# Will this change to a Trainium2 kernel pass its check?

The kernel runs 3 model parts in a row (glmedge, zamba, falcon3) on the 8 cores of one Trainium2 chip. It is written with Tile and Bass and kept as a source tree under src/, which a build step joins into one file. The check builds it, runs it in the instruction-level simulator with the race detector on, and compares the outputs with a reference. The source before the change passes.

## The change

~~~diff
--- a/src/common/sems.py
+++ b/src/common/sems.py
@@ -8,7 +8,7 @@
     oproj_pe oproj_dve oproj_act ss_pe ss_dve
     ffn_pe ffn_dve ffn_act down_pe down_dve down_act add_pe x2_dve x2_act
     zc_dve zc_act zp_pe zu_dve zn_dve dt_pe dt_dve dt_act run_pe run_dve run_tp run_act
-    cv_pe cv_act cv_dve lk_pe lk_act vd_pe vd_dve z_pe z_dve z_act
+    cv_pe cv_act cv_dve lk_pe lk_act vd_pe vd_dve z_pe zs_dve z_dve z_act
     fd_pe fd_act fd_dve mx_pe gt_dve gt_act zo_pe zo_dve zo_act za_pe x3_dve
     kt_pe kt_dve kt_act fx_dve fx_act fx_pool fx_pe x3_here fin_here
     out_pe out_act y_sent yo_done sent told
--- a/src/common/vectors.py
+++ b/src/common/vectors.py
@@ -14,7 +14,7 @@
         k.sp.dma_start(out=tile[:], in_=k.ins["glmedge_" + name].rearrange("(b p) i -> p b i", p=128)).then_inc(k.s.angles, 16)
 def load(k):
     t, ins = k.t, k.ins
-    put = lambda out, source: k.pool.dma_start(out=out, in_=source).then_inc(k.s.small, 16)
+    put = lambda out, source: k.sp.dma_start(out=out, in_=source).then_inc(k.s.small, 16)
     put(t.xown[:], ins["glmedge_x"].rearrange("(b p) d -> p b d", p=128)[:, :, bass.ds(k.pid * 256, 256)])
     for row, n, name in ((GM, 2, "glmedge_g_m"), (ZA, 2, "zamba_g_a"), (GO, 4, "zamba_g_o"), (FA, 2, "falcon3_g_a")):
         put(t.rows[row:row + n, :], ins[name].rearrange("(m p) -> m p", p=128))
--- a/src/falcon3/final.py
+++ b/src/falcon3/final.py
@@ -10,7 +10,7 @@
     a, b = (t.fsum[:, i, :].rearrange("p (h n i) -> p n h i", h=2, n=16) for i in range(2))
     k.dve.tensor_tensor(out=t.fy[:], in0=a, in1=b, op=OP.add).then_inc(s.fx_dve, 1)
     k.pe.wait_ge(s.fx_dve, 25)
-    k.pe.wait_ge(s.z_dve, 6)
+    k.pe.wait_ge(s.z_dve, 3)
     k.pe.wait_ge(s.fd_act, 12)
     for j, bank in enumerate(BANKS):
         ps = k.bank[bank].bitcast(BF16)
--- a/src/falcon3/loads.py
+++ b/src/falcon3/loads.py
@@ -1,4 +1,4 @@
-from src.common import exchange, stream
+from src.common import stream
 from src.falcon3 import plan
 def _cache(k, slots, name, free):
     out = []
@@ -8,7 +8,6 @@
         out.append((slot, free[i], [(to[:, a:a + 4, :], of[:, a:a + 4, :]) for a in (0, 4)]))
     return out
 def keys(k):
-    k.sp.wait_ge(k.s.recv[exchange.X2][2], 16)
     return _cache(k, plan.K, "k_past", (None, (k.s.down_pe, 12)))
 def loads(k):
     s, w = k.s, lambda name: k.ins["falcon3_" + name].rearrange("(k p) c -> p k c", p=128)
--- a/src/glmedge/down.py
+++ b/src/glmedge/down.py
@@ -1,15 +1,19 @@
 from src.common import exchange, norm, outputs, partial, stream, vectors
 from src.common.types import AF, OP
-from src.glmedge import plan
+from src.glmedge import ffn, plan
 def project(k, b, span):
     t, s = k.t, k.s
     if (b, span[0]) == (0, 0):
         for i in range(3):
             k.pe.wait_ge(s.full[plan.WD[i]], plan.FULL_WD[i])
-        k.pe.wait_ge(s.ffn_dve, 21)
+        k.pe.wait_ge(s.att_pt, 3)
+        k.pe.wait_ge(s.att_mix, 3)
+        k.pe.wait_ge(s.ss_dve, 2)
+    if span[0] == 0:
+        k.pe.wait_ge(s.ffn_dve, ffn.READY[b])
     weights = lambda j: stream.view(k, plan.WD[j // 2], 2, 2048)[:, j % 2, :]
     features = [t.hid[:, j, b * 128:(b + 1) * 128] for j in range(6)]
-    partial.groups(k, b, b, span, (0, 1, 2, 3), weights, features, (s.down_pe, s.down_act, s.down_dve))
+    partial.groups(k, b, b, span, (0, 1, 2), weights, features, (s.down_pe, s.down_act, s.down_dve))
     if span[-1] == 3:
         k.pool.wait_ge(s.down_act, 2 * b + 2)
         k.pool.wait_ge(s.down_dve, 2 * b + 2)
@@ -17,7 +21,7 @@
 def add(k, b):
     t, s, cols, ps = k.t, k.s, slice(b * 128, (b + 1) * 128), k.bank[6 + b % 2]
     k.pe.wait_ge(s.recv[exchange.PART][b], 16)
-    k.pe.wait_ge(s.ffn_dve, 17)
+    k.pe.wait_ge(s.ffn_dve, 17 if b else 14)
     if b == 2:
         k.pe.wait_ge(s.ss_dve, 4)
     partial.add(k, exchange.PART, b, ps[:, 0:256]).then_inc(s.add_pe, 1)
--- a/src/glmedge/ffn.py
+++ b/src/glmedge/ffn.py
@@ -1,12 +1,9 @@
 from src.common import exchange, matmul, norm, stream
 from src.common.types import AF, OP
 from src.glmedge import plan
-BLOCK_BANKS = (4, 6, 7)
-BANKS = {2: (0, 1), 3: (2, 3), 4: (4, 6), 5: (0, 1)}
-def _x(k, c, b):
-    return exchange.place(k, exchange.X1, b)[:, c // 2, c % 2 * 128:c % 2 * 128 + 128]
-def _weights(k, up, j):
-    return stream.area(k, plan.WGU[j // 3], 3, 2, 16, 384)[:, up, :, j % 3 * 128:j % 3 * 128 + 128]
+STEPS = ((0, 0), (1, 0), (0, 1), (1, 1), (2, 0), (2, 1))
+READY = (9, 12, 18)
+BANKS = ((4, 6), (7, 3))
 def statistics(k, b):
     k.act.preload_act_table_set(norm.TABLE)
     k.act.wait_ge(k.s.recv[exchange.X1][b], 16)
@@ -14,54 +11,35 @@
 def spread(k, b):
     k.pe.wait_ge(k.s.own_act, 2)
     norm.spread(k, 3 + b, 5, 3 * b + 9)
-def project_block(k, b):
-    s = k.s
-    if b == 0:
+def project(k, f):
+    s, (b, half) = k.s, STEPS[f]
+    if f in (0, 2):
         for up in range(2):
-            k.pe.wait_ge(s.full[plan.WGU[0] + up], 32)
+            k.pe.wait_ge(s.full[plan.WGU[half] + up], 32)
+    if f == 0:
         k.pe.wait_ge(s.att_act, 6)
-    k.pe.wait_ge(s.recv[exchange.X1][b], 16)
-    for up in range(2):
-        for j in range(2):
-            w = _weights(k, up, j)
-            pairs = [(w[:, c, :], _x(k, c, b)) for c in range(16)]
-            last = matmul.run(k, k.bank[BLOCK_BANKS[b]][:, (2 * up + j) * 128:(2 * up + j + 1) * 128], pairs)
-    last.then_inc(s.ffn_pe, 1)
-def project(k, j):
-    s = k.s
-    if j == 2:
-        k.pe.wait_ge(s.att_mix, 3)
-    elif j == 3:
+    elif f == 1:
         k.pe.wait_ge(s.ss_dve, 3)
     else:
-        k.pe.wait_ge(s.ffn_dve, {4: 5, 5: 11}[j])
+        k.pe.wait_ge(s.ffn_dve, 3 * f - 4)
+    k.pe.wait_ge(s.recv[exchange.X1][b], 16)
+    x, w = exchange.place(k, exchange.X1, b), stream.area(k, plan.WGU[half], 3, 2, 16, 384)
     for up in range(2):
-        if j == 3:
-            k.pe.wait_ge(s.full[plan.WGU[1] + up], 32)
-        w, ps = _weights(k, up, j), k.bank[BANKS[j][up]]
-        for b in range(3):
-            last = matmul.run(k, ps[:, b * 128:(b + 1) * 128], [(w[:, c, :], _x(k, c, b)) for c in range(16)])
+        for j in range(3):
+            pairs = [(w[:, up, c, j * 128:(j + 1) * 128], x[:, c // 2, c % 2 * 128:c % 2 * 128 + 128]) for c in range(16)]
+            last = matmul.run(k, k.bank[BANKS[f % 2][up]][:, j * 128:(j + 1) * 128], pairs)
         last.then_inc(s.ffn_pe, 1)
-def _finish(k, step, silu, gs, us, out):
-    k.act.wait_ge(k.s.ffn_dve, 3 * step + 1)
-    k.act.activation(silu, gs, AF.Silu).then_inc(k.s.ffn_act, 1)
-    k.dve.wait_ge(k.s.ffn_act, step + 1)
-    k.dve.wait_ge(k.s.ffn_dve, 3 * step + 2)
-    k.dve.tensor_tensor(out=out, in0=silu, in1=us, op=OP.mult).then_inc(k.s.ffn_dve, 1)
-def activate_block(k, b):
-    t, s, i, ps = k.t, k.s, b % 2, k.bank[BLOCK_BANKS[b]]
-    pair = lambda a: a.rearrange("p (j t) -> p j t", j=2)
-    bc = t.bc[:, 3 + b, :].unsqueeze(1).to_broadcast([128, 2, 128])
+def activate(k, f):
+    t, s, i, (b, half) = k.t, k.s, f % 2, STEPS[f]
+    three = lambda a: a.rearrange("p (j t) -> p j t", j=3)
+    bc = t.bc[:, 3 + b, :].unsqueeze(1).to_broadcast([128, 3, 128])
     k.dve.wait_ge(s.bc_act, 4 + b)
-    k.dve.wait_ge(s.ffn_pe, b + 1)
     for up, to in ((0, t.gs), (1, t.us)):
-        k.dve.tensor_tensor(out=pair(to[:, i, 0:256]), in0=pair(ps[:, up * 256:up * 256 + 256]), in1=bc, op=OP.mult).then_inc(s.ffn_dve, 1)
-    _finish(k, b, pair(t.silu[:, i, 0:256]), pair(t.gs[:, i, 0:256]), pair(t.us[:, i, 0:256]), t.hid[:, 0:2, b * 128:(b + 1) * 128])
-def activate(k, j):
-    t, s, i, step = k.t, k.s, (j + 1) % 2, j + 1
-    rows = t.bc[:, 3:6, :].rearrange("p b t -> p (b t)")
-    for up, to in ((0, t.gs), (1, t.us)):
-        k.dve.wait_ge(s.ffn_pe, 2 * j + up)
-        k.dve.tensor_tensor(out=to[:, i], in0=k.bank[BANKS[j][up]][:, 0:384], in1=rows, op=OP.mult).then_inc(s.ffn_dve, 1)
-    _finish(k, step, t.silu[:, i], t.gs[:, i], t.us[:, i], t.hid[:, j, :])
+        k.dve.wait_ge(s.ffn_pe, 2 * f + up + 1)
+        k.dve.tensor_tensor(out=three(to[:, i]), in0=three(k.bank[BANKS[i][up]][:, 0:384]), in1=bc, op=OP.mult).then_inc(s.ffn_dve, 1)
+    k.act.wait_ge(s.ffn_dve, 3 * f + 1)
+    k.act.activation(t.silu[:, i], t.gs[:, i], AF.Silu).then_inc(s.ffn_act, 1)
+    k.dve.wait_ge(s.ffn_act, f + 1)
+    k.dve.wait_ge(s.ffn_dve, 3 * f + 2)
+    k.dve.tensor_tensor(out=t.hid[:, 3 * half:3 * half + 3, b * 128:(b + 1) * 128], in0=three(t.silu[:, i]), in1=three(t.us[:, i]), op=OP.mult).then_inc(s.ffn_dve, 1)
 
--- a/src/glmedge/qkv.py
+++ b/src/glmedge/qkv.py
@@ -1,22 +1,23 @@
 from src.common import consts, matmul, stream
 from src.common.types import AF, OP
 from src.glmedge import plan
-def project(k, b, part):
+def project(k, b, i):
     t, s, ps = k.t, k.s, k.bank[2 + b % 2]
     kv, q = stream.view(k, plan.WKV, 2, 16, 128), stream.view(k, plan.WQ, 16, 256)
-    x = t.xg[:, :, b * 128:(b + 1) * 128]
-    if part == 0:
+    x, out = t.xg[:, :, b * 128:(b + 1) * 128], ps[:, i * 128:(i + 1) * 128]
+    if i == 0:
         if b == 0:
             k.pe.wait_ge(s.full[plan.WKV], 32)
-            k.pe.wait_ge(s.full[plan.WQ], 32)
         elif b == 2:
             k.pe.wait_ge(s.v_act, 1)
         k.pe.wait_ge(s.prep_dve, 4 * b + 4)
-        for i, w in enumerate((kv[:, 0], q[:, :, 0:128])):
-            matmul.run(k, ps[:, i * 128:(i + 1) * 128], [(w[:, c, :], x[:, c, :]) for c in range(16)])
+    elif (i, b) == (1, 0):
+        k.pe.wait_ge(s.full[plan.WQ], 32)
+    if i < 3:
+        w = kv[:, 0] if i == 0 else q[:, :, i * 128 - 128:i * 128]
+        matmul.run(k, out, [(w[:, c, :], x[:, c, :]) for c in range(16)])
         return
-    matmul.run(k, ps[:, 256:384], [(q[:, c, 128:256], x[:, c, :]) for c in range(16)])
-    matmul.run(k, ps[:, 384:512], [(x[:, c, :], kv[:, 1, c, :]) for c in range(16)]).then_inc(s.qkv_pe, 1)
+    matmul.run(k, out, [(x[:, c, :], kv[:, 1, c, :]) for c in range(16)]).then_inc(s.qkv_pe, 1)
     k.act.wait_ge(s.qkv_pe, b + 1)
     if b == 2:
         k.act.wait_ge(s.qkv_dve, 3)
--- a/src/schedule.py
+++ b/src/schedule.py
@@ -15,9 +15,10 @@
     for b in range(3):
         prep.fetch(k, b)
     vectors.angles(k)
-    for layer_loads in (loads.first, loads.early, vectors.steps, loads.late, zloads.early, floads.keys, floads.loads, floads.last):
+    stream.emit(k, loads.first(k))
+    vectors.load(k)
+    for layer_loads in (loads.early, vectors.steps, loads.late, zloads.early, zloads.last, floads.keys, floads.loads, floads.last):
         stream.emit(k, layer_loads(k))
-    vectors.load(k)
     k.act.preload_act_table_set(norm.TABLE)
     consts.emit(k)
     prep.gain(k)
@@ -31,30 +32,34 @@
     norm.spread(k, 0, 5, 6, 3)
     prep.scale_tables(k)
     prep.warm(k, 40)
-    qkv.project(k, 0, 0)
-    qkv.project(k, 0, 1)
+    for i in range(4):
+        qkv.project(k, 0, i)
     qkv.values(k, 0)
     qkv.project(k, 1, 0)
     qkv.rotate(k, 0)
     qkv.project(k, 1, 1)
-    qkv.values(k, 1)
+    qkv.project(k, 1, 2)
     attention.scores(k, 0)
     attention.exponents(k, 0)
     attention.divide(k, 0)
-    prep.own(k)
+    qkv.project(k, 1, 3)
+    qkv.values(k, 1)
     qkv.project(k, 2, 0)
     qkv.rotate(k, 1)
     attention.transpose(k, 0)
     qkv.project(k, 2, 1)
+    attention.mix(k, 0)
+    qkv.project(k, 2, 2)
     attention.scores(k, 1)
-    attention.mix(k, 0)
     attention.exponents(k, 1)
+    attention.divide(k, 1)
+    qkv.project(k, 2, 3)
+    qkv.values(k, 2)
+    attention.transpose(k, 1)
     qkv.rotate(k, 2)
-    qkv.values(k, 2)
-    attention.divide(k, 1)
+    attention.mix(k, 1)
+    prep.own(k)
     attention.scores(k, 2)
-    attention.transpose(k, 1)
-    attention.mix(k, 1)
     attention.exponents(k, 2)
     attention.divide(k, 2)
     oproj.project(k, 0)
@@ -62,60 +67,70 @@
     attention.mix(k, 2)
     oproj.residual(k, 0)
     oproj.project(k, 1)
+    oproj.hand_over(k, 0)
     oproj.residual(k, 1)
-    oproj.hand_over(k, 0)
     oproj.project(k, 2)
+    oproj.hand_over(k, 1)
     oproj.residual(k, 2)
-    oproj.hand_over(k, 1)
+    ffn.statistics(k, 0)
+    ffn.project(k, 0)
     oproj.hand_over(k, 2)
     oproj.tell(k)
-    ffn.statistics(k, 0)
-    ffn.project_block(k, 0)
     ffn.spread(k, 0)
-    ffn.activate_block(k, 0)
+    ffn.activate(k, 0)
     for b in (1, 2):
         ffn.statistics(k, b)
-        ffn.project_block(k, b)
+        ffn.project(k, b)
         ffn.spread(k, b)
-        ffn.activate_block(k, b)
-    for j in range(2, 6):
-        ffn.project(k, j)
-        ffn.activate(k, j)
+        ffn.activate(k, b)
+    ffn.project(k, 3)
+    ffn.activate(k, 3)
+    down.project(k, 0, FRONT + REAR)
+    ffn.project(k, 4)
+    ffn.activate(k, 4)
+    down.project(k, 1, FRONT)
+    down.add(k, 0)
+    down.project(k, 1, REAR)
+    ffn.project(k, 5)
+    down.hand_over(k, 0)
+    ffn.activate(k, 5)
     zprep.emit(k)
-    down.project(k, 0, FRONT + REAR)
-    down.project(k, 1, FRONT + REAR)
-    down.add(k, 0)
     down.project(k, 2, FRONT)
-    down.hand_over(k, 0)
+    down.add(k, 1)
     down.project(k, 2, REAR)
-    down.add(k, 1)
+    down.hand_over(k, 1)
 def zamba_front(k):
     project.statistics(k, 0)
-    project.project(k, 0, 0)
-    down.hand_over(k, 1)
-    project.project(k, 0, 1)
+    for part in range(2):
+        project.project(k, 0, part)
     dt.project(k, 0)
+    project.spread(k, 0)
+    project.scale(k, 0)
+    project.gate(k, 0, 0)
     down.add(k, 2)
     down.tell(k)
-    project.spread(k, 0)
-    project.scale(k, 0)
-    project.statistics(k, 1)
-    project.project(k, 1, 0)
+    project.gate(k, 0, 1)
     down.hand_over(k, 2)
     for b in range(2):
         down.store(k, b)
-    project.project(k, 1, 1)
+    project.statistics(k, 1)
+    for part in range(2):
+        project.project(k, 1, part)
     dt.project(k, 1)
     project.spread(k, 1)
     project.scale(k, 1)
     zprep.factors(k)
+    project.gate_scale(k, 0)
+    for part in range(2):
+        project.gate(k, 1, part)
     project.statistics(k, 2)
-    project.project(k, 2, 0)
-    project.project(k, 2, 1)
+    for part in range(2):
+        project.project(k, 2, part)
     dt.project(k, 2)
     dt.softplus(k)
     project.spread(k, 2)
     project.scale(k, 2)
+    project.gate_scale(k, 1)
     down.store(k, 2)
     dt.run(k)
     for i in range(4):
@@ -124,8 +139,6 @@
     for i in range(4, 6):
         conv.convolve(k, i)
     link.products(k)
-    for part in range(2):
-        project.gate(k, 0, part)
     for r in range(3):
         link.values(k, r)
 def zamba_back(k):
@@ -134,7 +147,6 @@
         scan.fade(k, 0, g, 0)
         turn(g)
     project.gate_silu(k, 0)
-    project.gate(k, 1, 0)
     scan.mix(k, 0, 0)
     scan.mix(k, 0, 1)
     gate.emit(k, 0)
@@ -151,13 +163,13 @@
     turn(5, 6)
     scan.fade(k, 1, 1, 1)
     turn(7, 8)
-    project.gate(k, 1, 1)
+    project.gate(k, 2, 0)
     project.gate_silu(k, 1)
     scan.mix(k, 1, 0)
     scan.mix(k, 1, 1)
     gate.emit(k, 1)
-    for part in range(2):
-        project.gate(k, 2, part)
+    project.gate(k, 2, 1)
+    project.gate_scale(k, 2)
     project.gate_silu(k, 2)
     zoproj.add(k, 0)
     turn(9, 10)
--- a/src/zamba/conv.py
+++ b/src/zamba/conv.py
@@ -3,6 +3,8 @@
     t, s = k.t, k.s
     k.pe.wait_ge(s.zu_dve, 6)
     k.pe.wait_ge(s.ss_dve, 6)
+    if i == 1:
+        k.pe.wait_ge(s.zs_dve, 2)
     if i < 2:
         q = slice(64 * i, 64 * i + 64)
         ps = k.bank[6 + i][0:64, 0:384]
--- a/src/zamba/dt.py
+++ b/src/zamba/dt.py
@@ -3,7 +3,7 @@
 def project(k, b):
     s = k.s
     if b == 0:
-        k.pe.wait_ge(s.ffn_dve, 16)
+        k.pe.wait_ge(s.ffn_dve, 17)
         k.pe.wait_ge(s.steps, 16)
     x = exchange.place(k, exchange.X2, b)
     pairs = [(x[:, c // 2, c % 2 * 128:c % 2 * 128 + 128], k.t.wdt[:, c, :]) for c in range(16)]
--- a/src/zamba/gate.py
+++ b/src/zamba/gate.py
@@ -12,7 +12,7 @@
     k.dve.wait_ge(s.gt_dve, 4 * b + 1)
     k.dve.tensor_tensor(out=t.ga[:], in0=k.bank[4][:], in1=t.skipv[:], op=OP.add).then_inc(s.gt_dve, 1)
     k.dve.wait_ge(s.gt_dve, 4 * b + 2)
-    k.dve.wait_ge(s.z_dve, 2 * b + 2)
+    k.dve.wait_ge(s.z_dve, b + 1)
     k.dve.wait_ge(s.gt_act, b)
     k.dve.tensor_tensor(out=t.gg[:], in0=t.ga[:], in1=t.sz[:, b % 2, :], op=OP.mult).then_inc(s.gt_dve, 1)
     k.dve.wait_ge(s.gt_dve, 4 * b + 3)
--- a/src/zamba/loads.py
+++ b/src/zamba/loads.py
@@ -1,5 +1,5 @@
 import concourse.bass as bass
-from src.common import stream
+from src.common import exchange, stream
 from src.zamba import plan
 def _halves(k, slots, of, free):
     out = []
@@ -12,11 +12,14 @@
     u, pair = k.ins["zamba_w_u"].rearrange("(k p) c -> p k c", p=128), k.pid // 2
     to = stream.view(k, plan.PG, 16, 128)
     out = [(plan.PG, (s.oproj_pe, 3), [(to[:, :, 64 * i:64 * i + 64], u[:, :, bass.ds(pair * 64 + c, 64)]) for i, c in enumerate((4096, 4352))])]
-    out += _halves(k, plan.V, u[:, :, bass.ds(k.pid * 512, 512)], ((s.qkv_pe, 3), (s.ffn_pe, 5)))
+    out += _halves(k, plan.V, u[:, :, bass.ds(k.pid * 512, 512)], ((s.qkv_pe, 3), (s.ffn_pe, 10)))
     out += _halves(k, plan.Z, k.ins["zamba_w_z"].rearrange("(k p) c -> p k c", p=128), (None, None))
-    of = k.ins["zamba_w_o"].rearrange("(j p) c -> p j c", p=128)
+    return out
+def last(k):
+    k.sp.wait_ge(k.s.recv[exchange.X2][2], 16)
+    of, out = k.ins["zamba_w_o"].rearrange("(j p) c -> p j c", p=128), []
     for i, slot in enumerate(plan.O):
         to = stream.view(k, slot, 2, 2048)
-        out.append((slot, (s.ffn_pe, 11), [(to[:, j], of[:, 2 * i + j]) for j in range(2)]))
+        out.append((slot, None, [(to[:, j], of[:, 2 * i + j]) for j in range(2)]))
     return out
 
--- a/src/zamba/plan.py
+++ b/src/zamba/plan.py
@@ -1,6 +1,7 @@
 from src.common.types import BF16, F32
 PLAN = [
-    ("diag", "scratch", 0, [128, 5, 4, 128], BF16), ("zs", "scratch", 0, [128, 512], F32), ("sz", "scratch", 2048, [128, 2, 512], BF16),
+    ("diag", "scratch", 0, [128, 5, 4, 128], BF16), ("sz", "scratch", 2048, [128, 2, 512], BF16),
+    ("zs", "gather", 20576, [128, 2, 512], BF16),
     ("skipv", "scratch", 4096, [128, 512], BF16),
     ("u", "scratch", 5120, [128, 5, 388], BF16), ("pz", "scratch", 5120, [128, 4, 512], BF16),
     ("uT", "scratch", 9216, [128, 4, 384], BF16), ("pg", "scratch", 12288, [64, 2, 384], BF16), ("link", "scratch", 13824, [128, 3, 384], BF16),
--- a/src/zamba/prep.py
+++ b/src/zamba/prep.py
@@ -4,7 +4,7 @@
 def emit(k):
     t, s = k.t, k.s
     made = lambda i: i.then_inc(s.zc_dve, 1)
-    k.dve.wait_ge(s.ffn_dve, 21)
+    k.dve.wait_ge(s.ffn_dve, 18)
     k.dve.wait_ge(s.own_act, 2)
     for b in range(5):
         for j in range(4):
--- a/src/zamba/project.py
+++ b/src/zamba/project.py
@@ -43,25 +43,32 @@
         if b == 0:
             for i in range(2):
                 k.pe.wait_ge(s.full[plan.Z[i]], plan.FULL_Z[i])
-            k.pe.wait_ge(s.cv_dve, 3)
-        else:
-            k.pe.wait_ge(s.z_dve, 2 * b - 1)
+        k.pe.wait_ge(s.x2_dve, 4)
+        k.pe.wait_ge(s.ss_dve, 5)
+        k.pe.wait_ge(s.zs_dve, b)
+        if b == 2:
+            k.pe.wait_ge(s.lk_act, 3)
     for j in (2 * part, 2 * part + 1):
-        last = matmul.run(k, k.bank[0][:, j * 128:(j + 1) * 128], [(_weights(k, plan.Z, c, slice(j * 128, j * 128 + 128)), _x(k, c, b)) for c in range(16)])
+        last = matmul.run(k, k.bank[7][:, j * 128:(j + 1) * 128], [(_weights(k, plan.Z, c, slice(j * 128, j * 128 + 128)), _x(k, c, b)) for c in range(16)])
     if part:
         last.then_inc(s.z_pe, 1)
+def gate_scale(k, b):
+    t, s = k.t, k.s
+    k.dve.wait_ge(s.z_pe, b + 1)
+    k.dve.wait_ge(s.x2_dve, 9)
+    if b == 2:
+        k.dve.wait_ge(s.z_dve, 1)
+    k.dve.tensor_tensor(out=t.zs[:, b % 2, :].rearrange("p (j t) -> p j t", j=4), in0=k.bank[7].rearrange("p (j t) -> p j t", j=4),
+                        in1=t.bc[:, b, :].unsqueeze(1).to_broadcast([128, 4, 128]), op=OP.mult).then_inc(s.zs_dve, 1)
 def gate_silu(k, b):
     t, s = k.t, k.s
-    k.dve.wait_ge(s.z_pe, b + 1)
-    k.dve.wait_ge(s.z_dve, 2 * b)
+    k.act.wait_ge(s.zs_dve, b + 1)
+    k.act.wait_ge(s.cv_dve, 6)
+    k.act.wait_ge(s.z_dve, b)
+    k.act.activation(t.th[:], t.zs[:, b % 2, :], AF.Tanh, scale=0.5).then_inc(s.z_act, 1)
+    k.dve.wait_ge(s.z_act, b + 1)
     k.dve.wait_ge(s.cv_pe, 6)
-    k.dve.tensor_tensor(out=t.zs[:].rearrange("p (j t) -> p j t", j=4), in0=k.bank[0][:].rearrange("p (j t) -> p j t", j=4),
-                        in1=t.bc[:, b, :].unsqueeze(1).to_broadcast([128, 4, 128]), op=OP.mult).then_inc(s.z_dve, 1)
-    k.act.wait_ge(s.z_dve, 2 * b + 1)
-    k.act.wait_ge(s.cv_dve, 6)
-    k.act.activation(t.th[:], t.zs[:], AF.Tanh, scale=0.5).then_inc(s.z_act, 1)
-    k.dve.wait_ge(s.z_act, b + 1)
     if b == 2:
         k.dve.wait_ge(s.gt_dve, 3)
-    k.dve.scalar_tensor_tensor(out=t.sz[:, b % 2, :], in0=t.th[:], scalar=1.0, in1=t.zs[:], op0=OP.add, op1=OP.mult).then_inc(s.z_dve, 1)
+    k.dve.scalar_tensor_tensor(out=t.sz[:, b % 2, :], in0=t.th[:], scalar=1.0, in1=t.zs[:, b % 2, :], op0=OP.add, op1=OP.mult).then_inc(s.z_dve, 1)
 
~~~

## Review

The diff moves zs to the gather region at byte 20576 and gives gate projections bank 7. Which tiles are placed in gather and scratch, with what offsets, and by which plan files?

~~~text
$ grep -rnE '"(gather|scratch)"|gather' src
src/common/norm.py:7:def gathered(k, n, parts, width, eps):
src/common/arena.py:16:    "const": (CONST, STATE), "state": (STATE, MESSAGE), "message": (MESSAGE, GATHER), "gather": (GATHER, WEIGHTS),
src/common/arena.py:17:    "weights": (WEIGHTS, KEYS), "keys": (KEYS, SCRATCH), "scratch": (SCRATCH, END),
src/common/stream.py:6:    ("late", "gather", exchange.SPARE, [128, SLOT_BYTES // 2], BF16),
src/common/util.py:4:from concourse.kernels.custom_comms.mesh import tile_mesh_allgather_device, tile_mesh_alltoall_device
src/common/util.py:43:    def gather(self, every, mine):
src/common/util.py:45:        tile_mesh_allgather_device(self.tc, every, mine, "R p c -> S p R c", replica_groups=GROUPS)
src/common/util.py:77:        self.gather(every[:], mine[:].rearrange("p b c -> p (b c)"))
src/common/exchange.py:10:    ("g_mix", "gather", 0, [128, 3, 8, 256], BF16), ("g_x2", "gather", 0, [128, 3, 8, 258], BF16),
src/common/exchange.py:11:    ("g_x1", "gather", 12384, [128, 3, 8, 258], BF16), ("g_part", "gather", 24768, [128, 3, 8, 258], BF16),
src/zamba/layer.py:53:        env.gather(xA[:], msg[:])
src/zamba/layer.py:136:        env.gather(gA[:], msg2[:])
src/zamba/project.py:28:    norm.gathered(k, 6 + b, exchange.sums(k, exchange.X2, b), 2048, k.t.eps5)
src/zamba/plan.py:3:    ("diag", "scratch", 0, [128, 5, 4, 128], BF16), ("zs", "scratch", 0, [128, 512], F32), ("sz", "scratch", 2048, [128, 2, 512], BF16),
src/zamba/plan.py:4:    ("skipv", "scratch", 4096, [128, 512], BF16),
src/zamba/plan.py:5:    ("u", "scratch", 5120, [128, 5, 388], BF16), ("pz", "scratch", 5120, [128, 4, 512], BF16),
src/zamba/plan.py:6:    ("uT", "scratch", 9216, [128, 4, 384], BF16), ("pg", "scratch", 12288, [64, 2, 384], BF16), ("link", "scratch", 13824, [128, 3, 384], BF16),
src/zamba/plan.py:7:    ("vd", "scratch", 16128, [128, 3, 512], BF16), ("ez", "scratch", 19200, [128, 2, 512], BF16),
src/zamba/oproj.py:25:    norm.gathered(k, 9 + b, exchange.sums(k, exchange.ZPART, b), 4096, t.eps5)
src/glmedge/layer.py:103:        env.gather(mixA[:], mixT[:].rearrange("p h t -> p (h t)"))
src/glmedge/layer.py:123:        env.gather(x1A[:], msg[:])
src/glmedge/layer.py:144:        env.gather(hidA[:], hid[:].rearrange("p j t -> p (j t)"))
src/glmedge/plan.py:4:    ("x", "gather", 12384, [128, 3, 2048], BF16), ("xg", "gather", 24768, [128, 16, 384], BF16),
src/glmedge/plan.py:9:    ("cosT", "scratch", 0, [128, 384], F32), ("sinT", "scratch", 1536, [128, 384], F32), ("raw", "scratch", 3072, [128, 2, 3, 128], BF16),
src/glmedge/plan.py:10:    ("ra", "scratch", 5632, [128, 3, 128], F32), ("rb", "scratch", 7168, [128, 3, 128], F32), ("rot", "scratch", 8704, [128, 3, 384], BF16),
src/glmedge/plan.py:11:    ("v", "scratch", 11008, [128, 3, 128], BF16),
src/glmedge/plan.py:12:    ("gs", "scratch", 0, [128, 2, 384], F32), ("us", "scratch", 3072, [128, 2, 384], F32), ("silu", "scratch", 6144, [128, 2, 384], F32),
src/glmedge/plan.py:13:    ("sq", "scratch", 11776, [128, 2, 2, 128], BF16),
src/glmedge/ffn.py:13:    norm.gathered(k, 3 + b, exchange.sums(k, exchange.X1, b), 2048, k.t.eps6)
src/falcon3/layer.py:100:        env.gather(every[:], part[:])
~~~

The grep placed g_x1 at gather 12384 and g_part at 24768, and a region called late at exchange.SPARE from src/common/stream.py:6. What is SPARE, and which regions do exchange messages cover?

~~~text
$ cat -n src/common/exchange.py | sed -n '1,80p'
1	from src.common.types import BF16, F32, GROUPS, I32
2	MIX, X1, PART, X2, ZPART = range(5)
3	KIND = ("mix", "x1", "part", "x2", "zpart")
4	TO_EACH = (False, False, True, False, True)
5	WIDTH = (256, 258, 258, 258, 258)
6	BYTES = 3 * 3 * 8 * 258 * 2
7	SPARE = 12384
8	CREDITS = 2
9	PLAN = [
10	    ("g_mix", "gather", 0, [128, 3, 8, 256], BF16), ("g_x2", "gather", 0, [128, 3, 8, 258], BF16),
11	    ("g_x1", "gather", 12384, [128, 3, 8, 258], BF16), ("g_part", "gather", 24768, [128, 3, 8, 258], BF16),
12	    ("m_mix", "message", 0, [128, 3, 256], BF16), ("m_x1", "message", 1536, [128, 3, 258], BF16),
13	    ("m_x2", "message", 3104, [128, 3, 258], BF16), ("m_part", "message", 4672, [128, 2, 8, 258], BF16),
14	]
15	def place(k, kind, b):
16	    return (k.t.g_mix, k.t.g_x1, k.t.g_part, k.t.g_x2, k.t.g_part)[kind][:, b]
17	def sums(k, kind, b):
18	    return place(k, kind, b)[:, :, 256:258].bitcast(F32).rearrange("p r o -> p (r o)")
19	def send(k, kind, b, message, sent, first=False):
20	    to = place(k, kind, b)[:, :, 0:message.shape[-1]].bitcast(I32)
21	    way = dict(rearrange="R p S c -> S p R c") if TO_EACH[kind] else dict(repeat="R p c -> S p R c")
22	    k.pool.remote_dma_broadcast_einops(to, message.bitcast(I32), remote_sem=k.s.recv[kind][b], local_sem=sent, bir_kernel_barrier=GROUPS if first else None, **way)
23	def tell(k, c, kind):
24	    k.pool.remote_sem_update_broadcast(k.s.credit[c], k.s.told, release=[place(k, kind, b) for b in range(3)])
~~~

The grep of gather left open who fills the slots of the late region. What are the slot numbers and sizes in the stream module?

~~~text
$ grep -rnE . src/common/stream.py
1:from src.common import exchange
2:from src.common.types import BF16
3:SLOTS, SLOT_BYTES, LATE = 12, 8192, 11
4:PLAN = [
5:    ("weights", "weights", 0, [128, LATE, SLOT_BYTES // 2], BF16),
6:    ("late", "gather", exchange.SPARE, [128, SLOT_BYTES // 2], BF16),
7:]
8:def view(k, slot, *dims):
9:    flat = k.t.weights[:, slot, :] if slot < LATE else k.t.late[:]
10:    n = 1
11:    for d in dims:
12:        n *= d
13:    names = " ".join(f"d{j}" for j in range(len(dims)))
14:    return flat[:, 0:n].rearrange(f"p ({names}) -> p {names}", **{f"d{j}": d for j, d in enumerate(dims)})
15:def area(k, slot, count, *dims):
16:    flat = k.t.weights[:, slot:slot + count, :].rearrange("p s c -> p (s c)")
17:    names = " ".join(f"d{j}" for j in range(len(dims)))
18:    return flat.rearrange(f"p ({names}) -> p {names}", **{f"d{j}": d for j, d in enumerate(dims)})
19:def emit(k, loads):
20:    for slot, free, parts in loads:
21:        if free is not None:
22:            k.sp.wait_ge(*free)
23:        assert len(parts) == 2
24:        for out, source in parts:
25:            k.sp.dma_start(out=out, in_=source).then_inc(k.s.full[slot], 16)
~~~

Still open is which tiles the layers place and which slots the layers use. What do the lines of the falcon3 plan file, with names of slots and tile offsets, show?

~~~text
$ grep -rnE '^[A-Z_, ]+ = |^    \("|^def ' src/falcon3/plan.py
2:SCALE = 0.0625
4:PLAN = [
5:    ("kT", "keys", 0, [128, 16, 2, 258], BF16), ("qm", "keys", 16512, [128, 2, 544], BF16), ("yo", "keys", 0, [32, 2048], BF16),
6:    ("m_x3", "message", 16000, [128, 8, 96], BF16), ("xr", "message", 14464, [128, 8, 96], BF16),
7:    ("fin", "weights", S4, [128, 8, 256], BF16),
8:    ("sx", "weights", S5, [128, 2, 32], BF16), ("fsq", "weights", S5 + 128, [128, 2, 32], BF16), ("fss", "weights", S5 + 256, [128, 16], F32),
9:    ("frs", "weights", S5 + 320, [128, 16], F32), ("fa", "weights", S5 + 384, [128, 8, 16], F32), ("ft", "weights", S5 + 896, [128, 2, 3, 16], F32),
10:    ("fp", "weights", S5 + 1280, [32, 258], BF16), ("fpT", "weights", S5 + 1824, [128, 2, 32], BF16), ("fpb", "weights", S5 + 1952, [128, 32], F32),
11:    ("fnew", "weights", S5 + 2080, [128, 2, 16, 2], F32), ("fmT", "weights", S5 + 2336, [128, 2, 16, 2], BF16), ("fstat", "weights", S5 + 2464, [32, 4], F32),
12:    ("part", "weights", S5 + 2496, [128, 256], BF16), ("fsum", "keys", 4096, [128, 2, 512], F32), ("fy", "keys", 8192, [128, 16, 2, 16], BF16),
14:K, V, Q, WK, WV, O = (8, 9), (3, 2), (10, 0), 11, 1, (8, 9)
15:FULL_K, FULL_V, FULL_Q, FULL_WK, FULL_WV, FULL_O = (32, 64), (96, 96), (64, 96), 32, 96, (64, 96)
~~~

Late spans gather bytes 12384 to 20576, so zs begins where late ends and lies inside g_x1. K is slots 8 and 9, WK is 11. Which slots does glmedge use?

~~~text
$ grep -rnE '^[A-Z_0-9, ]+ = .|^    \("|\bFRONT\b|\bREAR\b' src/glmedge
src/glmedge/plan.py:2:SCALE = 0.088388348
src/glmedge/plan.py:3:PLAN = [
src/glmedge/plan.py:4:    ("x", "gather", 12384, [128, 3, 2048], BF16), ("xg", "gather", 24768, [128, 16, 384], BF16),
src/glmedge/plan.py:5:    ("xT", "state", 0, [128, 2, 384], BF16), ("xTg", "state", 1536, [128, 2, 384], F32), ("x1", "state", 4608, [128, 2, 384], F32),
src/glmedge/plan.py:6:    ("x2", "state", 7680, [128, 2, 384], BF16), ("hid", "message", 12928, [128, 6, 384], BF16),
src/glmedge/plan.py:7:    ("p", "keys", 0, [128, 6, 384], BF16), ("pT", "keys", 4608, [128, 2, 3, 384], BF16), ("junk", "keys", 9216, [128, 2048], BF16),
src/glmedge/plan.py:8:    ("cosd", "keys", 13312, [128, 3, 128], BF16), ("sind", "keys", 14080, [128, 3, 128], BF16), ("stat", "keys", 14848, [128, 4, 6], F32),
src/glmedge/plan.py:9:    ("cosT", "scratch", 0, [128, 384], F32), ("sinT", "scratch", 1536, [128, 384], F32), ("raw", "scratch", 3072, [128, 2, 3, 128], BF16),
src/glmedge/plan.py:10:    ("ra", "scratch", 5632, [128, 3, 128], F32), ("rb", "scratch", 7168, [128, 3, 128], F32), ("rot", "scratch", 8704, [128, 3, 384], BF16),
src/glmedge/plan.py:11:    ("v", "scratch", 11008, [128, 3, 128], BF16),
src/glmedge/plan.py:12:    ("gs", "scratch", 0, [128, 2, 384], F32), ("us", "scratch", 3072, [128, 2, 384], F32), ("silu", "scratch", 6144, [128, 2, 384], F32),
src/glmedge/plan.py:13:    ("sq", "scratch", 11776, [128, 2, 2, 128], BF16),
src/glmedge/plan.py:15:WKV, WQ, WO, WGU, WD = 0, 1, 2, (3, 6), (9, 10, 0)
src/glmedge/plan.py:16:FULL_WD = (32, 32, 64)
src/glmedge/ffn.py:4:BLOCK_BANKS = (4, 6, 7)
src/glmedge/ffn.py:5:BANKS = {2: (0, 1), 3: (2, 3), 4: (4, 6), 5: (0, 1)}
~~~

The waits of the load streams are still open. Which loads of falcon3 fill which slots, and after which semaphores?

~~~text
$ grep -rnE '^(def|[A-Z_0-9, ]+ =)|out|return|wait|to =|append' src/falcon3/loads.py
3:def _cache(k, slots, name, free):
4:    out = []
7:        to = stream.view(k, slot, 8, 512)
8:        out.append((slot, free[i], [(to[:, a:a + 4, :], of[:, a:a + 4, :]) for a in (0, 4)]))
9:    return out
10:def keys(k):
11:    k.sp.wait_ge(k.s.recv[exchange.X2][2], 16)
12:    return _cache(k, plan.K, "k_past", (None, (k.s.down_pe, 12)))
13:def loads(k):
15:    out, used = [], (s.zp_pe, 3)
17:        to = stream.view(k, slot, 8, 512)
18:        out.append((slot, None, [(to[:, a:a + 4, :], w("w_q")[:, 8 * i + a:8 * i + a + 4, :]) for a in (0, 4)]))
20:        to = stream.view(k, slot, 16, 256)
21:        out.append((slot, free, [(to[:, a:a + 8, :], w(name)[:, a:a + 8, :]) for a in (0, 8)]))
22:    return out + _cache(k, plan.V, "v_past", (None, None))
23:def last(k):
24:    out, w = [], k.ins["falcon3_w_o"].rearrange("(k p) c -> p k c", p=128)
26:        to = stream.view(k, slot, 2, 2048)
27:        out.append((slot, ((k.s.kt_pe, 16), (k.s.x3_here, 16))[i], [(to[:, a], w[:, 2 * i + a, :]) for a in (0, 1)]))
28:    return out
~~~

Slot 9 is both WD[0] and K[1], and slot 8 lies in the second WGU area. Hazards to decide: banks 7, 3, 4 and 6 under the new order, stale counts of z_dve, small and down_pe, zs against late. Who uses banks and these counts?

~~~text
$ grep -rnE 'bank\[|BANKS|s\.z_dve|s\.z_pe|s\.small|\.down_pe|\.ffn_pe' src
src/common/norm.py:18:    t, s, ps = k.t, k.s, k.bank[bank][:, first:first + 128 * count]
src/common/partial.py:7:        ps, before = k.bank[banks[i % len(banks)]], i - len(banks)
src/common/vectors.py:17:    put = lambda out, source: k.pool.dma_start(out=out, in_=source).then_inc(k.s.small, 16)
src/common/vectors.py:34:    k.pe.wait_ge(k.s.small, SMALL)
src/zamba/link.py:5:    places = [k.bank[6][:, 0:384], k.bank[7][:, 0:256], k.bank[7][:, 256:384]]
src/zamba/link.py:12:    t, s, half = k.t, k.s, k.bank[1 + r][:].bitcast(BF16)
src/zamba/project.py:21:        matmul.run(k, k.bank[b % 2][:, j * 128:(j + 1) * 128], [(_weights(k, plan.V, c, slice(j * 128, j * 128 + 128)), _x(k, c, b)) for c in range(16)])
src/zamba/project.py:24:        matmul.run(k, k.bank[2 + b % 2][:, 0:128], [(w[:, c, :], _x(k, c, b)) for c in range(16)]).then_inc(s.zp_pe, 1)
src/zamba/project.py:38:    k.dve.tensor_tensor(out=t.u[:, 0:4, cols], in0=k.bank[b % 2][:].rearrange("p (j t) -> p j t", j=4), in1=t.bc[:, b, :].unsqueeze(1).to_broadcast([128, 4, 128]), op=OP.mult).then_inc(s.zu_dve, 1)
src/zamba/project.py:39:    k.dve.tensor_tensor(out=t.u[:, 4, cols], in0=k.bank[2 + b % 2][:, 0:128], in1=t.bc[:, b, :], op=OP.mult).then_inc(s.zu_dve, 1)
src/zamba/project.py:48:            k.pe.wait_ge(s.z_dve, 2 * b - 1)
src/zamba/project.py:50:        last = matmul.run(k, k.bank[0][:, j * 128:(j + 1) * 128], [(_weights(k, plan.Z, c, slice(j * 128, j * 128 + 128)), _x(k, c, b)) for c in range(16)])
src/zamba/project.py:52:        last.then_inc(s.z_pe, 1)
src/zamba/project.py:55:    k.dve.wait_ge(s.z_pe, b + 1)
src/zamba/project.py:56:    k.dve.wait_ge(s.z_dve, 2 * b)
src/zamba/project.py:58:    k.dve.tensor_tensor(out=t.zs[:].rearrange("p (j t) -> p j t", j=4), in0=k.bank[0][:].rearrange("p (j t) -> p j t", j=4),
src/zamba/project.py:59:                        in1=t.bc[:, b, :].unsqueeze(1).to_broadcast([128, 4, 128]), op=OP.mult).then_inc(s.z_dve, 1)
src/zamba/project.py:60:    k.act.wait_ge(s.z_dve, 2 * b + 1)
src/zamba/project.py:66:    k.dve.scalar_tensor_tensor(out=t.sz[:, b % 2, :], in0=t.th[:], scalar=1.0, in1=t.zs[:], op0=OP.add, op1=OP.mult).then_inc(s.z_dve, 1)
src/zamba/dt.py:10:    matmul.run(k, k.bank[4][:, 8 * b:8 * b + 8], pairs).then_inc(s.dt_pe, 1)
src/zamba/dt.py:16:        k.dve.scalar_tensor_tensor(out=t.dx[:, b, :], in0=k.bank[4][:, 8 * b:8 * b + 8], scalar=t.rs[:, 6 + b:7 + b], in1=t.heads[:, 0, :], op0=OP.mult, op1=OP.add).then_inc(s.dt_dve, 1)
src/zamba/dt.py:30:    t, s, ps = k.t, k.s, k.bank[4]
src/zamba/dt.py:48:    t, s, half = k.t, k.s, k.bank[4][:].bitcast(BF16)
src/zamba/gate.py:13:    k.dve.tensor_tensor(out=t.ga[:], in0=k.bank[4][:], in1=t.skipv[:], op=OP.add).then_inc(s.gt_dve, 1)
src/zamba/gate.py:15:    k.dve.wait_ge(s.z_dve, 2 * b + 2)
src/zamba/gate.py:28:    s, ps = k.s, k.bank[5][:, 384 + b:385 + b]
src/zamba/conv.py:8:        ps = k.bank[6 + i][0:64, 0:384]
src/zamba/conv.py:11:        ps = k.bank[i - 2][:, 0:384]
src/zamba/loads.py:15:    out += _halves(k, plan.V, u[:, :, bass.ds(k.pid * 512, 512)], ((s.qkv_pe, 3), (s.ffn_pe, 5)))
src/zamba/loads.py:20:        out.append((slot, (s.ffn_pe, 11), [(to[:, j], of[:, 2 * i + j]) for j in range(2)]))
src/zamba/scan.py:10:    ps, cols, row = k.bank[2 + q % 2], slice(b * 128, b * 128 + 128), slice(r * 128, r * 128 + 128)
src/zamba/scan.py:45:        out = k.bank[4][64 * (h % 2):64 * (h % 2) + 64, h // 2 * 128:h // 2 * 128 + 128]
src/zamba/oproj.py:22:    t, s, cols, ps = k.t, k.s, slice(b * 128, (b + 1) * 128), k.bank[5]
src/zamba/oproj.py:39:    outputs.turn(k, 1, b, k.t.x3, k.bank[5][:])
src/glmedge/down.py:12:    partial.groups(k, b, b, span, (0, 1, 2, 3), weights, features, (s.down_pe, s.down_act, s.down_dve))
src/glmedge/down.py:18:    t, s, cols, ps = k.t, k.s, slice(b * 128, (b + 1) * 128), k.bank[6 + b % 2]
src/glmedge/down.py:33:    s, ps = k.s, k.bank[6 + b % 2]
src/glmedge/down.py:46:    outputs.turn(k, 0, b, k.t.x2, k.bank[5][:])
src/glmedge/attention.py:11:        ps, u = k.bank[6 + h], 2 * b + h
src/glmedge/attention.py:24:        k.act.activation(t.p[:, u, :n], k.bank[6 + u % 2][:, :n], AF.Exp, bias=t.stat[:, 1, u:u + 1], scale=plan.SCALE, accum_out=t.stat[:, 2, u:u + 1]).then_inc(s.att_act, 1)
(77 lines in all)
~~~

Turns and link are still to be read; the list showed gate.py:15, link banks 6 and 7, conv bank 6 + i, and the small increments in vectors.load. Consts.emit follows the moved vectors.load in the schedule. What does consts.emit write, and on which engines?

~~~text
$ cat -n src/common/consts.py | sed -n '1,60p'
1	from src.common.types import BF16, F32, OP
2	PLAN = [
3	    ("ident", "const", 0, [128, 128], BF16), ("identf", "const", 256, [128, 128], F32), ("tri", "const", 768, [128, 128], F32),
4	    ("onesf", "const", 1280, [128, 128], F32), ("ones", "const", 1792, [128, 128], BF16), ("mask", "const", 2048, [128, 128], BF16),
5	    ("maskT", "const", 2304, [128, 128], BF16), ("perm", "const", 2560, [128, 128], BF16), ("pick", "const", 2816, [128, 8, 128], BF16),
6	    ("eps6", "const", 6112, [128, 1], F32), ("eps5", "const", 6144, [128, 1], F32),
7	]
8	IDENT, PERM, TRI, MASKS, PICK, QM = 10, 12, 3, 5, 9, 10
9	def emit(k):
10	    dve, pool, s, t = k.dve, k.pool, k.s, k.t
11	    done = lambda i: i.then_inc(s.const_dve, 1)
12	    made = lambda i: i.then_inc(s.const_pool, 1)
13	    made(pool.memset(t.identf[:], 0.0))
14	    done(dve.memset(t.ones[:], 1.0))
15	    done(dve.memset(t.onesf[:], 1.0))
16	    done(dve.memset(t.mask[:], 0.0))
17	    done(dve.memset(t.maskT[:], 0.0))
18	    done(dve.memset(t.cosd[:], 1.0))
19	    done(dve.memset(t.sind[:], 0.0))
20	    done(dve.memset(t.perm[:], 0.0))
21	    done(dve.memset(t.eps6[:], 1e-6))
22	    done(dve.memset(t.eps5[:], 1e-5))
23	    pool.wait_ge(s.const_pool, 1)
24	    made(pool.affine_select(out=t.identf[:], in_=t.identf[:], compare_op=OP.not_equal, fill=1.0, base=0, pattern=[[-1, 128]], channel_multiplier=1))
25	    dve.wait_ge(s.const_pool, 2)
26	    done(dve.tensor_copy(t.ident[:], t.identf[:]))
27	    dve.wait_ge(s.const_dve, IDENT)
28	    to, of = (a[:, 0:64].rearrange("p (i two) -> p i two", two=2) for a in (t.perm, t.ident))
29	    done(dve.tensor_scalar(out=to[:, :, 0], in0=of[:, :, 1], scalar1=-1.0, scalar2=None, op0=OP.mult))
30	    done(dve.tensor_copy(to[:, :, 1], of[:, :, 0]))
31	    pool.wait_ge(s.const_dve, 4)
32	    made(pool.affine_select(out=t.tri[:], in_=t.onesf[:], compare_op=OP.is_ge, fill=0.0, base=0, pattern=[[1, 128]], channel_multiplier=-1))
33	    made(pool.affine_select(out=t.mask[:], in_=t.mask[:], compare_op=OP.is_ge, fill=-1e30, base=0, pattern=[[-1, 128]], channel_multiplier=1))
34	    made(pool.affine_select(out=t.maskT[:], in_=t.maskT[:], compare_op=OP.is_ge, fill=-1e30, base=0, pattern=[[1, 128]], channel_multiplier=-1))
35	    made(pool.memset(t.pick[:], 0.0))
36	    for j in range(3):
37	        pool.wait_ge(s.const_pool, 6 + j)
38	        made(pool.affine_select(out=t.pick[:], in_=t.pick[:], compare_op=OP.not_equal, fill=1.0, base=-8 * j, pattern=[[-1, 8], [0, 128]], channel_multiplier=1))
39	    made(pool.memset(t.qm[:], 0.0))
~~~

Consts.emit runs on dve and pool, writing constants, cosd, sind and the qm zeros at line 39; it waits on const counts, not on small. The qm zeros need a consumer, and turn needs its banks. Which lines of falcon3's attend take banks, kT or qm, and wait?

~~~text
$ grep -rnE 'bank|BANK|t\.kT|t\.qm|QM|wait_ge|^def |place\(|late|plan\.W|plan\.K' src/falcon3/attend.py
4:def scores(k):
6:    k.pe.wait_ge(s.const_pool, consts.QM)
7:    k.pe.wait_ge(s.kt_dve, 8)
8:    k.pe.wait_ge(s.fx_dve, 13)
11:            last = k.pe.matmul(k.bank[1][0:32, 0:257], t.qm[:, c, b * 32:b * 32 + 32], t.kT[:, b, c, 0:257], start=b + c == 0, stop=b == 15 and c == 1)
13:def softmax(k):
14:    t, s, ps, st = k.t, k.s, k.bank[1][0:32, 0:257], k.t.fstat
16:    k.dve.wait_ge(s.fx_pe, 3)
18:    k.dve.wait_ge(s.fx_dve, 14)
20:    k.act.wait_ge(s.fx_dve, 15)
22:    k.dve.wait_ge(s.fx_act, 8)
24:    k.dve.wait_ge(s.fx_dve, 16)
26:def turn(k):
28:    half, row = k.bank[1][:].bitcast(BF16), k.bank[1][:, 64:96]
29:    k.pe.wait_ge(s.fx_dve, 17)
33:    k.dve.wait_ge(s.fx_pe, 4)
36:    k.dve.wait_ge(s.fx_dve, 19)
40:def mix(k):
41:    t, s, ps = k.t, k.s, k.bank[1]
42:    k.pe.wait_ge(s.fx_dve, 19)
44:        k.pe.wait_ge(s.full[plan.V[i]], plan.FULL_V[i])
51:    k.dve.wait_ge(s.fx_pe, 5)
52:    k.dve.wait_ge(s.fx_dve, 20)
~~~

Attend.scores reads qm and kT into bank 1 after const_pool QM; the zeroing itself is untimed against tiles in keys. What are the region sizes, and which lines refer to qm, slots and FULL counts?

~~~text
$ grep -rnE '"(keys|weights)", |t\.qm|^[A-Z0-9_, ]+ = \(?[0-9(BC]|"(rows|gains|xown|th|bc|cols)"|^(CONST|STATE|MESSAGE|GATHER|WEIGHTS|KEYS|SCRATCH|END)|t\.fy|t\.yo' src
src/main.py:2:ALL = ("core_a", "core_b", "hbm")
src/main.py:3:QUAD = ("core_a", "core_b")
src/schedule.py:12:FRONT, REAR = (0, 1), (2, 3)
src/common/norm.py:5:    ("bc", "state", 9216, [128, 6, 128], F32),
src/common/outputs.py:24:    k.sp.dma_start(out=k.outs[2][:, :], in_=k.t.yo[:])
src/common/outputs.py:28:    out[(s.yo_done, 2)] = [k.t.yo[:]]
src/common/outputs.py:29:    rest = [t[:] for t in k.placed if t.name != k.t.yo.name] + [k.psum[:]]
src/common/arena.py:7:FIRST, END = 16512, 229344
src/common/arena.py:8:CONST = FIRST
src/common/arena.py:9:STATE = CONST + 7168
src/common/arena.py:10:MESSAGE = STATE + 14080
src/common/arena.py:11:GATHER = MESSAGE + 17536
src/common/arena.py:12:WEIGHTS = GATHER + exchange.BYTES
src/common/arena.py:13:KEYS = WEIGHTS + stream.LATE * stream.SLOT_BYTES
src/common/arena.py:14:SCRATCH = KEYS + 18720
src/common/stream.py:3:SLOTS, SLOT_BYTES, LATE = 12, 8192, 11
src/common/stream.py:5:    ("weights", "weights", 0, [128, LATE, SLOT_BYTES // 2], BF16),
src/common/consts.py:8:IDENT, PERM, TRI, MASKS, PICK, QM = 10, 12, 3, 5, 9, 10
src/common/consts.py:39:    made(pool.memset(t.qm[:], 0.0))
src/common/vectors.py:4:    ("rows", "const", 4864, [32, 128], BF16), ("vec", "const", 5120, [128, 32], F32), ("heads", "const", 5248, [128, 3, 8], BF16),
src/common/vectors.py:6:    ("cosn", "const", 5664, [128, 3, 32], BF16), ("sinn", "const", 5856, [128, 3, 32], BF16), ("xown", "state", 12288, [128, 3, 256], BF16),
src/common/vectors.py:8:GM, ZA, GO, FA, COS, SIN, TAPS = 0, 2, 4, 8, 10, 11, 12
src/common/vectors.py:9:SMALL = 16 * 16
src/common/exchange.py:3:KIND = ("mix", "x1", "part", "x2", "zpart")
src/common/exchange.py:4:TO_EACH = (False, False, True, False, True)
src/common/exchange.py:5:WIDTH = (256, 258, 258, 258, 258)
src/common/exchange.py:6:BYTES = 3 * 3 * 8 * 258 * 2
src/common/exchange.py:7:SPARE = 12384
src/common/exchange.py:8:CREDITS = 2
src/common/types.py:5:T = 384
src/build.py:14:NAME = (SRC / "NAME").read_text().strip()
src/build.py:15:FUNCS = (ast.FunctionDef, ast.AsyncFunctionDef, ast.Lambda)
src/build.py:16:COMPS = (ast.ListComp, ast.SetComp, ast.DictComp, ast.GeneratorExp)
src/zamba/layer.py:30:        with nc.allow_non_contiguous_dma("gains"):
src/zamba/layer.py:55:        bc = env.rowbc(pool, rs, "bc")
src/zamba/plan.py:9:    ("zy", "state", 3072, [128, 2, 128], F32), ("nrun", "state", 4096, [128, 384], BF16), ("th", "state", 4864, [128, 512], BF16),
src/zamba/plan.py:17:PG, V, Z, O = 2, (1, 3), (4, 5), (6, 7)
src/zamba/plan.py:18:FULL_PG, FULL_V, FULL_Z, FULL_O = 64, (64, 64), (64, 32), (64, 64)
src/glmedge/layer.py:21:        with nc.allow_non_contiguous_dma("gains"):
src/glmedge/plan.py:2:SCALE = 0.088388348
(64 lines in all)
~~~

Regions: late ends at 20576 exactly, qm ends at 18688 within the 18720 of keys, and Z, O lie in slots 4 to 7. Open: who writes bank 7 between gate(2, 0) and gate_scale(2), and banks 3, 4, 6 before ffn. Which groups and turns take these banks?

~~~text
$ grep -rnE 'partial\.groups\(k|BANKS( =|\[|\))|bank\[[a-z]+\]|ps(,| =)[^=]*bank\[|bank\[[0-9] \+ [a-z]|def turn\(|s\.(x2_dve|zs_dve|fd_act), |lk_act, |k\.bank\[[0-9]\]\[:\]\.bitcast|k\.bank for' src
src/common/norm.py:18:    t, s, ps = k.t, k.s, k.bank[bank][:, first:first + 128 * count]
src/common/outputs.py:5:def turn(k, i, b, own, ps):
src/common/vectors.py:33:def turn(k, half):
src/zamba/link.py:10:        k.act.activation(t.link[:, r, r * 128:], places[r], AF.Copy, scale=0.25).then_inc(s.lk_act, 1)
src/zamba/link.py:12:    t, s, half = k.t, k.s, k.bank[1 + r][:].bitcast(BF16)
src/zamba/project.py:24:        matmul.run(k, k.bank[2 + b % 2][:, 0:128], [(w[:, c, :], _x(k, c, b)) for c in range(16)]).then_inc(s.zp_pe, 1)
src/zamba/project.py:39:    k.dve.tensor_tensor(out=t.u[:, 4, cols], in0=k.bank[2 + b % 2][:, 0:128], in1=t.bc[:, b, :], op=OP.mult).then_inc(s.zu_dve, 1)
src/zamba/dt.py:30:    t, s, ps = k.t, k.s, k.bank[4]
src/zamba/dt.py:47:def turn(k):
src/zamba/dt.py:48:    t, s, half = k.t, k.s, k.bank[4][:].bitcast(BF16)
src/zamba/gate.py:28:    s, ps = k.s, k.bank[5][:, 384 + b:385 + b]
src/zamba/conv.py:8:        ps = k.bank[6 + i][0:64, 0:384]
src/zamba/conv.py:11:        ps = k.bank[i - 2][:, 0:384]
src/zamba/scan.py:10:    ps, cols, row = k.bank[2 + q % 2], slice(b * 128, b * 128 + 128), slice(r * 128, r * 128 + 128)
src/zamba/scan.py:17:        k.pe.wait_ge(s.fd_act, q - 1)
src/zamba/scan.py:27:    k.act.activation(t.ez[:, q % 2, :], ps[:], AF.Exp).then_inc(s.fd_act, 1)
src/zamba/scan.py:28:    k.dve.wait_ge(s.fd_act, q + 1)
src/zamba/scan.py:29:    k.dve.wait_ge(s.lk_act, 3)
src/zamba/prep.py:17:    k.dve.wait_ge(s.x2_dve, 7)
src/zamba/prep.py:25:    k.act.wait_ge(s.x2_dve, 7)
src/zamba/oproj.py:9:        k.pe.wait_ge(s.lk_act, 3)
src/zamba/oproj.py:12:    partial.groups(k, 3 + b, b, span, (6, 7), weights, [t.mg[:, b % 2, j, :] for j in range(4)], (s.zo_pe, s.zo_act, s.zo_dve))
src/zamba/oproj.py:22:    t, s, cols, ps = k.t, k.s, slice(b * 128, (b + 1) * 128), k.bank[5]
src/glmedge/down.py:12:    partial.groups(k, b, b, span, (0, 1, 2, 3), weights, features, (s.down_pe, s.down_act, s.down_dve))
src/glmedge/down.py:18:    t, s, cols, ps = k.t, k.s, slice(b * 128, (b + 1) * 128), k.bank[6 + b % 2]
src/glmedge/down.py:25:    k.dve.tensor_tensor(out=t.x2[:, :, cols], in0=ps[:, 0:256].rearrange("p (m t) -> p m t", m=2), in1=t.x1[:, :, cols], op=OP.add).then_inc(s.x2_dve, 1)
src/glmedge/down.py:26:    k.dve.wait_ge(s.x2_dve, 3 * b + 1)
src/glmedge/down.py:28:        k.dve.tensor_scalar(out=t.m_x2[:, b, m * 128:(m + 1) * 128], in0=t.x2[:, m, cols], scalar1=t.vec[:, vectors.ZA + m:vectors.ZA + m + 1], scalar2=None, op0=OP.mult).then_inc(s.x2_dve, 1)
src/glmedge/down.py:29:    k.act.wait_ge(s.x2_dve, 3 * b + 1)
src/glmedge/down.py:33:    s, ps = k.s, k.bank[6 + b % 2]
src/glmedge/down.py:40:    k.pool.wait_ge(s.x2_dve, 3 * b + 3)
src/glmedge/down.py:45:    k.pe.wait_ge(k.s.x2_dve, 3 * b + 1)
src/glmedge/attention.py:11:        ps, u = k.bank[6 + h], 2 * b + h
src/glmedge/attention.py:24:        k.act.activation(t.p[:, u, :n], k.bank[6 + u % 2][:, :n], AF.Exp, bias=t.stat[:, 1, u:u + 1], scale=plan.SCALE, accum_out=t.stat[:, 2, u:u + 1]).then_inc(s.att_act, 1)
src/glmedge/attention.py:33:    t, s, half = k.t, k.s, k.bank[0][:].bitcast(BF16)
src/glmedge/attention.py:44:    t, s, ps = k.t, k.s, k.bank[1]
src/glmedge/ffn.py:4:BLOCK_BANKS = (4, 6, 7)
src/glmedge/ffn.py:5:BANKS = {2: (0, 1), 3: (2, 3), 4: (4, 6), 5: (0, 1)}
src/glmedge/ffn.py:28:            last = matmul.run(k, k.bank[BLOCK_BANKS[b]][:, (2 * up + j) * 128:(2 * up + j + 1) * 128], pairs)
src/glmedge/ffn.py:41:        w, ps = _weights(k, up, j), k.bank[BANKS[j][up]]
(58 lines in all)
~~~

The grep showed zamba/oproj.py:12 cycling banks 6 and 7 through partial.groups, with lk_act 3 as its guard at line 9; the gate accumulation now shares bank 7. In what order do zoproj.project, project.gate, gate_silu, scan.fade and scan.mix stand in zamba_back?

~~~text
$ cat -n src/schedule.py | sed -n '122,200p'
122	        conv.convolve(k, i)
123	    dt.turn(k)
124	    for i in range(4, 6):
125	        conv.convolve(k, i)
126	    link.products(k)
127	    for part in range(2):
128	        project.gate(k, 0, part)
129	    for r in range(3):
130	        link.values(k, r)
131	def zamba_back(k):
132	    turn = lambda *which: [keys.turn(k, i) for i in which]
133	    for g in range(2):
134	        scan.fade(k, 0, g, 0)
135	        turn(g)
136	    project.gate_silu(k, 0)
137	    project.gate(k, 1, 0)
138	    scan.mix(k, 0, 0)
139	    scan.mix(k, 0, 1)
140	    gate.emit(k, 0)
141	    scan.fade(k, 1, 0, 0)
142	    turn(2)
143	    scan.fade(k, 1, 0, 1)
144	    turn(3, 4)
145	    zoproj.project(k, 0, FRONT)
146	    gate.sums(k, 0)
147	    zoproj.project(k, 0, REAR)
148	    for b in range(3):
149	        outputs.arrived(k, 0, b)
150	    scan.fade(k, 1, 1, 0)
151	    turn(5, 6)
152	    scan.fade(k, 1, 1, 1)
153	    turn(7, 8)
154	    project.gate(k, 1, 1)
155	    project.gate_silu(k, 1)
156	    scan.mix(k, 1, 0)
157	    scan.mix(k, 1, 1)
158	    gate.emit(k, 1)
159	    for part in range(2):
160	        project.gate(k, 2, part)
161	    project.gate_silu(k, 2)
162	    zoproj.add(k, 0)
163	    turn(9, 10)
164	    tokens.emit(k)
165	    for r in range(3):
166	        scan.fade(k, 2, 0, r)
167	        turn(11 + r)
168	    turn(14, 15)
169	    zoproj.project(k, 1, FRONT)
170	    gate.sums(k, 1)
171	    zoproj.project(k, 1, REAR)
172	    fqkv.statistics(k)
173	    fqkv.project(k)
174	    fqkv.rotate(k)
175	    zoproj.store(k, 0)
176	    scan.mix(k, 2, 0)
177	    for r in range(3):
178	        scan.fade(k, 2, 1, r)
179	    scan.mix(k, 2, 1)
180	    gate.emit(k, 2)
181	    attend.scores(k)
182	    attend.softmax(k)
183	    zoproj.add(k, 1)
184	    zoproj.project(k, 2, FRONT)
185	    zoproj.store(k, 1)
186	    gate.sums(k, 2)
187	    attend.turn(k)
188	    zoproj.project(k, 2, REAR)
189	    attend.mix(k)
190	    foproj.project(k)
191	    zoproj.add(k, 2)
192	    zoproj.store(k, 2)
193	    for b in range(2):
194	        outputs.arrived(k, 1, b)
195	    final.emit(k)
196	def run(tc, ins, outs):
197	    k = Kernel(tc, ins, outs)
198	    k.stage = outputs.staging(k)
199	    done = {}
200	    with tc.tile_critical(name="stack", done=done):
~~~

Lines 131 to 195 place zoproj.project(0) at 145 and 147 before gate(2, 0), and zoproj.project(1) at 169 after gate(2, part) at 160. Still unread are the waits inside keys.turn, partial.groups and zamba project.project lines 10 to 24. Does the changed kernel hold despite these open orders?

## Verdict

1. The change reorders ffn by block and half, cuts down to banks 0 to 2, moves the gate sums to bank 7 and zs to gather 20576. 2. Memory: late is 12384 + 8192 = 20576, so zs starts at its end. zs takes 2048 bytes, ending at 22624 below g_part at 24768. It shares g_x1, whose reads by ffn.project come before ffn_dve 18. 3. Counts: step 4 is the last of half 0 and ends at ffn_pe 10, the wait for slot 3. READY 9, 12, 18 closes each block of hid. Bank 6 is read by step 4 until ffn_dve 14, bank 7 by step 5 until 16; down.add waits 14 and 17. 4. Loads: zloads.last waits on X2[2] before slots 6 and 7, and keys follows it on sp. 5. Bank 7: conv waits zs_dve 2, gate(2) waits lk_act 3. zs[0] is rewritten after z_dve 1. 6. The risk that weighs most is bank 7 between zoproj.project(0) and gate(2, 0), and gate_scale(2) before zoproj.project(1). Turns 5 to 8 and 9 to 15 stand between and likely order both; those waits were not read, so this stays open. 7. Also open: group 11 of down now ends in bank 2 before project.project(0), whose guard was not read; it is likely present. On balance the kernel likely passes.

Forecast: passes.

## The check

~~~text
tile_stack_glmedge_zamba_falcon3.py: 40 modules, 1546 lines
Relative error of output 0 in the simulator: 4.443e-03
Relative error of output 1 in the simulator: 6.790e-03
Relative error of output 2 in the simulator: 7.848e-03
1 passed
~~~

## What the pass rests on

The check passed with errors from 4.443e-03 to 7.848e-03, so the two orders left open did hold. The patch takes away the wait on zs_dve in project.gate. Does anything else order the second gate's matmuls in bank 7 after the read of the first gate's sums?

The wait of project.gate on zs_dve b keeps the PE from writing the next block's sums into bank 7 until gate_scale has read those of the block before. For block 1 the PE has otherwise the fixed waits x2_dve 4 and ss_dve 5, both older than gate_scale(0), which stands on the DVE behind project.scale(k, 1). Without it, the write of gate(1) and the read of gate_scale(0) should be unordered, and the race detector should report bank 7.

~~~diff
--- a/src/zamba/project.py
+++ b/src/zamba/project.py
@@ -45,7 +45,6 @@
                 k.pe.wait_ge(s.full[plan.Z[i]], plan.FULL_Z[i])
         k.pe.wait_ge(s.x2_dve, 4)
         k.pe.wait_ge(s.ss_dve, 5)
-        k.pe.wait_ge(s.zs_dve, b)
         if b == 2:
             k.pe.wait_ge(s.lk_act, 3)
     for j in (2 * part, 2 * part + 1):
~~~

A data race: the race detector likely stops the run with a RaceCondition in PSUM bank 7, between the matmul of project.gate and the DVE read in gate_scale.

~~~text
tile_stack_glmedge_zamba_falcon3.py: 40 modules, 1545 lines
E   concourse.bass_interp.WorkerRaceCondition: Worker process crashed during simulation: 1 (exit code 1), 2 (exit code 1), 3 (exit code 1), 4 (exit code 1), 5 (exit code 1), 6 (exit code 1), 7 (exit code 1)
E   Worker 1 raised bass_rust.PsumBankConflict: PSUM bank conflict (core 0): DVE READ(psum) and the earlier PE WRITE(psum) both use PSUM bank 7, partitions 0-31, and nothing orders them: the earlier instruction is PE instruction #1660 and engine DVE is only synchronized with PE instructions through #1620. Two engines may not access one 2048-byte PSUM bank within the same 32-partition quadrant at the same time, reads included and whether or not their bytes overlap (here partitions 0-127 on PE and 0-127 on DVE): the bank is one single-ported RAM per partition and the hardware does not arbitrate. On trn2 the NEFF runs to completion and NRT reports TRAINIUM_NC_ERROR_TYPE_PSUM_COLLISION (NRT_EXEC_COMPLETED_WITH_ERR, code 1004), a colliding read can return corrupted data and a colliding Activation or DVE write is mostly dropped; measured for every pairing of a PE write, an Activation read or write and a DVE read or write in one block, clean across quadrants and across banks. Order the two with a semaphore wait, or put them on different banks. (neuron-cc's scheduler fences such pairs, in a 
E   Prior Instruction I-2599 :  PE Matmult out=[dt.float32@psum_set+3840:[[4096, 128], [1, 128]]] in=[dt.bfloat16@timed_kernel/g_x2_126_set+2966:[[6192, 128], [1, 128]], dt.bfloat16@timed_kernel/weights_133_set+20224:[[45056, 128], [1, 128]]] start_tensor_calc=False stop_tensor_calc=False tile_size=(128, 128) tile_position=(0, 0)  layer=timed_kernel
E   Current Instruction I-2557 : DVE TensorTensor wait:S[x2_dve]>=9 out=[dt.bfloat16@timed_kernel/zs_162_set:[[1024, 128], [1, 512]]] in=[dt.float32@psum_set+3584:[[4096, 128], [1, 512]], dt.float32@timed_kernel/bc_124_set:[[768, 128], [0, 4], [1, 128]]] op=AluOpType.mult  update:S[zs_dve]++1 layer=timed_kernel
E   Prior WRITE AP: PhysicalAccessPattern(ap=[[4096, 128], [1, 128]], offset=3840, dtype=dt.float32, dynamic_ap_info=None, memref='psum', memsetref='psum_set', shape_register=None, bass_ap=None)
E   Current READ AP: PhysicalAccessPattern(ap=[[4096, 128], [1, 512]], offset=3584, dtype=dt.float32, dynamic_ap_info=None, memref='psum', memsetref='psum_set', shape_register=None, bass_ap=None)
E   Prior Instruction Traceback:
E     File "test_sim_stack_glmedge_zamba_falcon3.py", line 1161, in test_tile_stack_glmedge_zamba_falcon3
E       _rtest()
E     File "test_sim_stack_glmedge_zamba_falcon3.py", line 867, in test_tile_stack_glmedge_zamba_falcon3
E       _ret = tile_stack_glmedge_zamba_falcon3_kernel(tc, ins, outs)
E     File "src/main.py:16, in tile_stack_glmedge_zamba_falcon3_kernel
E       schedule__run(tc, ins, outs)
E     File "src/schedule.py:215, in schedule__run
E       schedule__zamba_front(k)
E     File "src/schedule.py:125, in schedule__zamba_front
E       zamba_project__gate(k, 1, part)
E     File "src/zamba/project.py:51, in zamba_project__gate
E       last = common_matmul__run(k, k.bank[7][:, j * 128:(j + 1) * 128], [(zamba_project___weights(k, zamba_plan__Z, c, slice(j * 128, j * 128 + 128)), zamba_project___x(k, c, b)) for c in range(16)])
E     File "src/common/matmul.py:4, in common_matmul__run
E       ins = k.pe.matmul(out, lhsT, rhs, start=first and i == 0, stop=last and i == len(pairs) - 1)
E   Current Instruction Traceback:
E     File "test_sim_stack_glmedge_zamba_falcon3.py", line 1161, in test_tile_stack_glmedge_zamba_falcon3
E       _rtest()
E     File "test_sim_stack_glmedge_zamba_falcon3.py", line 867, in test_tile_stack_glmedge_zamba_falcon3
E       _ret = tile_stack_glmedge_zamba_falcon3_kernel(tc, ins, outs)
E     File "src/main.py:16, in tile_stack_glmedge_zamba_falcon3_kernel
E       schedule__run(tc, ins, outs)
E     File "src/schedule.py:215, in schedule__run
E       schedule__zamba_front(k)
E     File "src/schedule.py:123, in schedule__zamba_front
E       zamba_project__gate_scale(k, 0)
E     File "src/zamba/project.py:60, in zamba_project__gate_scale
E       k.dve.tensor_tensor(out=t.zs[:, b % 2, :].rearrange("p (j t) -> p j t", j=4), in0=k.bank[7].rearrange("p (j t) -> p j t", j=4),
E   (The other workers' errors are in this exception's `raised`, and on stderr.)
1 failed
~~~

## Why

In src/zamba/project.py the change moves the gate sums from bank 0 to bank 7. For blocks 1 and 2 project.gate waits on zs_dve b, a count that the DVE raises with its read of the bank in gate_scale. The changed kernel passed. With that wait taken out, worker 1 raised PsumBankConflict: nothing ordered the DVE read of bank 7 in gate_scale(0) with a PE matmul of gate(1). The runs do not isolate the placement of zs, the order of the loads or the waits around zoproj.project. In these sources each later block's gate sums go to the bank that the block before used, behind a PE wait on a count raised by the DVE read of that bank; the changed kernel passed with this wait and failed without it.

Read before the verdict: src/common/exchange.py:1-80, src/common/consts.py:1-60, src/schedule.py:122-200.
